# Will this change to a Trainium2 kernel pass its check?

The kernel runs 4 model parts in a row (falcon, t5enc, olmo, t5dec) on the 8 cores of one Trainium2 chip. It is written with Tile and Bass and kept as a source tree under src/, which a build step joins into one file. The check builds it, runs it in the instruction-level simulator with the race detector on, and compares the outputs with a reference. The source before the change passes.

## The change

~~~diff
--- a/src/common/columns.py
+++ b/src/common/columns.py
@@ -1,5 +1,6 @@
 from src.common import norms
 from src.common.dims import ACT, ALU, BF, CORES, D, F32, GROUP, KT, P
+from src.common.exchange import LANES
 from src.common.proj import COLUMN, accumulate
 FLIGHT = 6.5
 def gather(k, spot, own, squares=None, skip=0):
@@ -10,7 +11,7 @@
         every = k.put("squares", [CORES, n], F32, skip=n * 4)
         outs.append(every[:])
     k.lanes[0] += 1
-    with k.tc.collective(replica_groups=GROUP, shared_outs=outs, sems=len(outs), stream=(k.channel, "columns", k.lanes[0] % 2)) as cc:
+    with k.tc.collective(replica_groups=GROUP, shared_outs=outs, sems=len(outs), stream=(k.channel, "columns", k.lanes[0] % LANES)) as cc:
         inc = cc.remote_dma_broadcast_einops(full[:], own.rearrange("p m t -> p (m t)"), remote_sem=cc.sems[0], repeat="R p f -> S p R f")
         if squares is not None:
             cc.remote_dma_broadcast_einops(every[:], squares, remote_sem=cc.sems[1], repeat="R p f -> S (R p) f")
@@ -22,7 +23,7 @@
     _, count, n = own.shape
     full = k.put(spot, [P, CORES, count * n], BF, skip)
     k.lanes[0] += 1
-    with k.tc.collective(replica_groups=GROUP, shared_outs=[full[:]], sems=1, stream=(k.channel, "columns", k.lanes[0] % 2)) as cc:
+    with k.tc.collective(replica_groups=GROUP, shared_outs=[full[:]], sems=1, stream=(k.channel, "columns", k.lanes[0] % LANES)) as cc:
         inc = cc.remote_dma_broadcast_einops(full[:], own.rearrange("p m t -> p (m t)"), remote_sem=cc.sems[0], repeat="R p f -> S p R f")
         cc.wait_inc(cc.sems[0], inc, acquire=[full[:]])
     return full[:].rearrange("p r (j t) -> p r j t", j=count)
--- a/src/common/exchange.py
+++ b/src/common/exchange.py
@@ -10,7 +10,7 @@
     ht = k.put(spot, [P, CORES, count * BLOCK], BF)
     gather(k, ht, hown, [(lo * BLOCK, min(lo + step, count) * BLOCK) for lo in range(0, count, step)])
     return ht
-LANES = 3
+LANES = 4
 def scatter_rows(k, dst, src):
     k.lanes[0] += 1
     with k.tc.collective(replica_groups=GROUP, shared_outs=[dst], sems=1, stream=(k.channel, k.lanes[0] % LANES)) as cc:
--- a/src/common/flip.py
+++ b/src/common/flip.py
@@ -3,7 +3,7 @@
     rows, size = part.rows, part.size
     hown = k.put("hown", [P, part.count, KT, SHARE], BF, skip=part.first * KT * SHARE * 2)
     source = xn[rows, :].rearrange("r (k p) -> r k p" if natural else "r (p k) -> r k p", k=KT)
-    banks = k.ring(k.banks[2:4])
+    banks = k.ring(k.banks[-2:])
     spread = lambda v, half: v[:, half * 8 : half * 8 + 8].unsqueeze(1).unsqueeze(3).to_broadcast([P, part.count, 8, SHARE])
     for half in range(2):
         flat = banks.next([P, 8, size], BF)
--- a/src/common/partial.py
+++ b/src/common/partial.py
@@ -39,8 +39,10 @@
             if len(self.arriving) > 1:
                 yield from self.adds(banks)
     def finish(self, banks):
+        wait = FLIGHT
         while self.arriving:
-            yield idle(FLIGHT, True)
+            yield idle(wait, True)
+            wait = 3.0
             for _, us, _ in self.adds(banks):
                 yield busy(us, True)
 
--- a/src/common/parts.py
+++ b/src/common/parts.py
@@ -20,6 +20,7 @@
         return [(s, min(2, self.last - s)) for s in range(self.first, self.last, 2)]
 ALL = Part(0, 8)
 FALCON_MAIN, FALCON_TAIL = Part(0, 6), Part(6, 8)
+NEXT_MAIN = FALCON_MAIN
 ENC_MAIN, ENC_TAIL = Part(4, 6), Part(0, 4)
 OLMO, DEC = Part(4, 6), Part(4, 5)
 
--- a/src/common/plan.py
+++ b/src/common/plan.py
@@ -28,8 +28,8 @@
     "yrow": _at((ROWS + 16 * KB, 4, "start o_out")),
     "kc": _all(CROSS, 4 * KB),
     "vc": _all(CROSS + 4 * KB, 4 * KB),
-    "ht": _at((HT, 32, "start f_attn"), (HT, 24, "f_out e_qkv"), (HT, 8, "e_out o_qkv")),
-    "ht2": _at((HT + 24 * KB, 8, "f_out e_in"), (HT + 8 * KB, 16, "e_out o_qkv")),
+    "ht": _at((HT, 24, "start e_attn"), (HT, 8, "e_out o_qkv")),
+    "ht2": _at((HT + 24 * KB, 8, "start e_in"), (HT + 8 * KB, 16, "e_out o_qkv")),
     "xt": _at((HT + 24 * KB, 8, "o_in o_mlp"), (HT + 24 * KB, 8, "d_in d_mlp")),
     "mixf": _at((HT, 8, "o_attn o_out"), (HT, 4, "d_self d_cross")),
     "yf": _at((HT + 8 * KB, 8, "o_out o_mlp"), (HT + 4 * KB, 4, "d_self d_mlp")),
@@ -47,7 +47,7 @@
     "qt": _heads(QKV, QKV + 9 * KB),
     "kt": _heads(QKV + 4 * KB, QKV + 10 * KB),
     "v": _heads(QKV + 8 * KB, QKV + 11 * KB),
-    "vt": _at((QKV + 12 * KB, 4, "f_qkv f_qkv"), (QKV + 12 * KB, 4, "e_qkv e_qkv")),
+    "vt": _at((QKV + 12 * KB, 4, "f_qkv f_out"), (QKV + 12 * KB, 4, "e_qkv e_qkv")),
     "hid": _at((QKV, 12, "f_mlp f_mlp"), (QKV, 4, "e_mlp e_mlp"), (QKV, 4, "o_mlp o_mlp"), (QKV, 4, "d_mlp d_mlp")),
     "hid2": _at((QKV + 12 * KB, 4, "f_mlp e_in"), (QKV + 4 * KB, 5, "e_mlp o_out")),
     "memt": _at((WORK, 16, "start f_qkv")),
@@ -83,6 +83,6 @@
     def __init__(self, scores, probs, mix, proj):
         self.scores, self.probs, self.mix, self.proj = scores, probs, mix, proj
 WIDE = AttentionBanks((0, 2), (4, 5), 6, (7,))
-def narrow(half):
-    return AttentionBanks(half[:1], half[2:3], half[3], half)
+TAIL_HIGH = AttentionBanks((4, 6), (2,), 3, HIGH)
+TAIL_LOW = AttentionBanks((0, 2), (4,), 5, LOW)
 
--- a/src/common/show.py
+++ b/src/common/show.py
@@ -4,7 +4,7 @@
 def steps(k, x, out, blocks, after=None):
     if after:
         yield until(lambda: after.done)
-    flips = k.ring(k.banks[2:4])
+    flips = k.ring(k.banks[-2:])
     for b in blocks:
         rows = k.put("orow", [P, D], BF)
         for half in range(2):
--- a/src/falcon/layer.py
+++ b/src/falcon/layer.py
@@ -1,13 +1,15 @@
-from src.common import norms, publish, residual, rows
+from src.common import flip, norms, publish, residual, rows
 from src.common.attention import Attention
-from src.common.chains import Side, fork, idle, join
+from src.common.chains import Side, busy, fork, idle, join
 from src.common.dims import BF, D, F32, P
+from src.common.exchange import BLOCK, gather_blocks
 from src.common.heads_out import HeadsOut
 from src.common.parts import ALL, FALCON_MAIN, FALCON_TAIL
-from src.common.plan import HIGH, LOW, WIDE, narrow
-from src.common.renew import normed
-from src.falcon import alibi, mlp, qkv
+from src.common.plan import HIGH, LOW, TAIL_HIGH, WIDE
+from src.common.renew import GATHER, NORM, normed
+from src.falcon import alibi, mlp
 from src.falcon import config as c
+from src.falcon.qkv import Qkv
 def inputs(k):
     x = rows.load_own(k, k.ins["falcon_x"])
     vecs = k.vectors.load("falcon", "g_a b_a b_q b_k b_v")
@@ -20,26 +22,27 @@
     k = k.at("f_in", HIGH, "main")
     yield fork(memory)
     yield idle(8.0)
-    ht = yield from normed(k, x, ALL, norms.layer_norm, c.EPS, vecs["g_a"], vecs["b_a"])
+    ht, ht2 = yield from all_normed(k, x, vecs)
     k.consts.more()
     k = k.at("f_qkv", LOW)
     gap = alibi.band(k)
     soon()
-    q, keys, v = yield from qkv.steps(k, ht, vecs)
+    qkv = Qkv(k, vecs)
+    yield from qkv.steps(k, ht, FALCON_MAIN)
     yield join(memory)
     k = k.at("f_attn", LOW)
     mixt, x1 = k.put("mixt", [P, 2, c.TOKENS], BF), k.put("x", [P, D], F32)
     bias = lambda i: lambda n, count: (k.consts.pick[32 * n : 32 * n + 2, i, 0:count], bias_rows[32 * n : 32 * n + 2, :])
     def attention(here, part, banks):
         out = HeadsOut(here, part, mixt, here.stream.use("falcon.w_o"), residual.add_to(here, x, x1), here.ring(banks.proj), bias(0))
-        return out, Attention(here, banks, c.HEAD, q, keys, v, lambda qb: qb + 1, lambda h, qb: alibi.of_block(gap, h, qb), 1.0, out.done)
+        return out, Attention(here, banks, c.HEAD, qkv.q, qkv.keys, qkv.v, lambda qb: qb + 1, lambda h, qb: alibi.of_block(gap, h, qb), 1.0, out.done)
     out, heads = attention(k, FALCON_MAIN, WIDE)
     yield from out.beside(heads.steps(FALCON_MAIN.blocks))
     y = k.shared["y0"] = k.put("yrow", [P, D], BF)
     adds = Side(tail_adds(k, Side(tail_mlp(k, x1, vecs, bias))))
-    before = Side(tail_attention(k, attention, adds))
+    before = Side(tail_attention(k, qkv, ht2, attention, adds))
     yield fork(before)
-    k = k.at("f_out", LOW)
+    k = k.at("f_out", LOW[:2])
     yield from out.rest(k.ring())
     ht = yield from normed(k, x1, FALCON_MAIN, norms.layer_norm, c.EPS, vecs["g_m"], vecs["b_m"])
     yield join(before)
@@ -48,9 +51,21 @@
     partial, banks = yield from mlp.steps(k, ht, FALCON_MAIN, "hid", vecs, residual.add_to(k, x1, y), bias(1), adds)
     yield from partial.finish(banks)
     return y, k.shared["tail mlp"]
-def tail_attention(k, attention, adds):
+def all_normed(k, x, vecs):
+    xn = k.put("xn", [P, D], BF)
+    norms.layer_norm(k, x, xn, ALL.rows, c.EPS)
+    yield idle(NORM, True)
+    hown = flip.rows_to_channels(k, xn, ALL, vecs["g_a"], vecs["b_a"])
+    yield busy(1.5)
+    split = FALCON_MAIN.count * BLOCK
+    ht = gather_blocks(k, "ht", hown[:, 0:split], FALCON_MAIN.count)
+    ht2 = gather_blocks(k, "ht2", hown[:, split:], FALCON_TAIL.count)
+    yield idle(GATHER)
+    return ht, ht2
+def tail_attention(k, qkv, ht, attention, adds):
     k = k.at("f_out", HIGH, "tail")
-    out, heads = attention(k, FALCON_TAIL, narrow(HIGH))
+    yield from qkv.steps(k, ht, FALCON_TAIL)
+    out, heads = attention(k, FALCON_TAIL, TAIL_HIGH)
     yield from heads.steps(FALCON_TAIL.blocks)
     yield from out.flush()
     k.shared["tail"] = out
--- a/src/falcon/qkv.py
+++ b/src/falcon/qkv.py
@@ -1,20 +1,21 @@
 from src.common import flip, proj
 from src.common.dims import ALU, BF, HEADS_DIM, P
-from src.common.parts import ALL
 from src.falcon import config as c
-def steps(k, ht, vecs):
-    q, keys, vt = (k.put(spot, [P, 2, c.TOKENS], BF) for spot in ("qt", "kt", "vt"))
-    v = k.put("v", [P, c.BLOCKS, HEADS_DIM], BF)
-    banks, flips = k.ring(k.banks[0:3]), k.ring(k.banks[3:4])
-    def biased(out, bias, scale, tokens):
-        def done(m, psum):
-            k.dve.tensor_scalar(out=out[:, m, tokens], in0=psum[:], scalar1=bias[:, m : m + 1], scalar2=scale, op0=ALU.add, op1=ALU.mult)
-        return done
-    for chunk in ALL.chunks(4):
-        tokens = ALL.tokens(chunk)
-        for name, out, scale in (("v", vt, 1.0), ("q", q, c.SCALE), ("k", keys, 1.0)):
-            w = k.stream.use("falcon.w_" + name)
-            yield from proj.transposed(k, w, range(2), ht, chunk, biased(out, vecs["b_" + name], scale, tokens), banks)
-        flip.columns_to_rows(k, vt, v, tokens, flips)
-    return q, keys, v
+class Qkv:
+    def __init__(self, k, vecs):
+        self.vecs = vecs
+        self.q, self.keys, self.vt = (k.put(spot, [P, 2, c.TOKENS], BF) for spot in ("qt", "kt", "vt"))
+        self.v = k.put("v", [P, c.BLOCKS, HEADS_DIM], BF)
+    def steps(self, k, ht, part):
+        banks, flips = k.ring(k.banks[:-1]), k.ring(k.banks[-1:])
+        def biased(out, bias, scale, tokens):
+            def done(m, psum):
+                k.dve.tensor_scalar(out=out[:, m, tokens], in0=psum[:], scalar1=bias[:, m : m + 1], scalar2=scale, op0=ALU.add, op1=ALU.mult)
+            return done
+        for chunk in part.chunks(4):
+            tokens = part.tokens(chunk)
+            for name, out, scale in (("v", self.vt, 1.0), ("q", self.q, c.SCALE), ("k", self.keys, 1.0)):
+                w = k.stream.use("falcon.w_" + name)
+                yield from proj.transposed(k, w, range(2), ht, chunk, biased(out, self.vecs["b_" + name], scale, tokens), banks)
+            flip.columns_to_rows(k, self.vt, self.v, tokens, flips)
 
--- a/src/olmo/layer.py
+++ b/src/olmo/layer.py
@@ -3,12 +3,13 @@
 from src.common.chains import Side, busy, fork, idle, join
 from src.common.dims import ACT, ALU, BF, F32, KT, P
 from src.common.parts import OLMO
-from src.common.plan import HIGH, LOW, narrow
+from src.common.plan import HIGH, LOW, AttentionBanks
 from src.common.renew import as_is
 from src.common.wide_glu import WideGlu
 from src.olmo import qkv
 from src.olmo import config as c
 from src.olmo.config import Columns
+MAIN_HIGH = AttentionBanks((4, 5), (6,), 7, ())
 def main(k, x, before, vecs, late):
     k = k.at("o_in", HIGH, "main")
     xt = yield from as_is(k, x, OLMO)
@@ -20,7 +21,7 @@
     mixt = k.put("mixt", [P, 2, c.TOKENS], BF)
     def done(qb, flat):
         k.copy(mixt[:, :, qb * P : (qb + 1) * P], flat[:])
-    heads = Attention(k, narrow(HIGH), c.HEAD, q, keys, v, lambda qb: qb + 1, lambda h, qb: k.consts.causal[:, (1 - qb) * P :], c.SCALE, done)
+    heads = Attention(k, MAIN_HIGH, c.HEAD, q, keys, v, lambda qb: qb + 1, lambda h, qb: k.consts.causal[:, (1 - qb) * P :], c.SCALE, done)
     yield from heads.steps(OLMO.blocks)
     mixed = columns.gather(k, "mixf", mixt[:])
     yield fork(Side(publish.steps(k, x, OLMO, k.outs[1], "y1_main"), True))
--- a/src/t5enc/layer.py
+++ b/src/t5enc/layer.py
@@ -4,11 +4,13 @@
 from src.common.dims import ACT, BF, D, F32, P
 from src.common.heads_out import HeadsOut
 from src.common.parts import ENC_MAIN, ENC_TAIL, FALCON_MAIN
-from src.common.plan import HIGH, LOW, narrow
+from src.common.plan import HIGH, LOW, TAIL_LOW, AttentionBanks
 from src.common.renew import normed
-from src.t5enc import bias, qkv
+from src.t5enc import bias
 from src.t5enc import config as c
+from src.t5enc.qkv import Qkv
 TILES = c.OWN_HIDDEN // P
+MAIN_HIGH = AttentionBanks((4, 0), (6, 2), 7, HIGH)
 def main(k, x, before, flat, vecs, late):
     k = k.at("e_in", HIGH, "main")
     ht = yield from normed(k, x, FALCON_MAIN, norms.rms_norm, c.EPS, vecs["g_a"])
@@ -16,13 +18,14 @@
     k = k.at("e_qkv", HIGH)
     yield fork(Side(publish.steps(k, x, FALCON_MAIN, k.outs[0], "y0_main"), True))
     band = bias.band(k, flat)
-    q, keys, v = yield from qkv.steps(k, ht)
+    qkv = Qkv(k)
+    yield from qkv.steps(k, ht)
     k = k.at("e_attn", HIGH)
     mixt, x1 = k.put("mixt", [P, 2, c.TOKENS], BF), k.put("x", [P, D], F32)
     def attention(here, part, banks):
         out = HeadsOut(here, part, mixt, here.stream.use("t5enc.w_o"), residual.add_to(here, x, x1), here.ring(banks.proj))
-        return out, Attention(here, banks, c.HEAD, q, keys, v, lambda qb: c.BLOCKS, lambda h, qb: bias.of_block(band, h, qb), 1.0, out.done)
-    out, heads = attention(k, ENC_MAIN, narrow(HIGH))
+        return out, Attention(here, banks, c.HEAD, qkv.q, qkv.keys, qkv.v, lambda qb: c.BLOCKS, lambda h, qb: bias.of_block(band, h, qb), 1.0, out.done)
+    out, heads = attention(k, ENC_MAIN, MAIN_HIGH)
     yield from heads.steps(ENC_MAIN.blocks)
     y = k.shared["y1"] = k.put("yrow", [P, D], BF)
     down = Side(tail_down(k))
@@ -30,7 +33,7 @@
     adds = Side(tail_adds(k, after))
     before = Side(tail_attention(k, attention, adds))
     yield fork(before)
-    k = k.at("e_out", HIGH)
+    k = k.at("e_out", HIGH[2:])
     yield from out.rest(k.ring())
     ht = yield from normed(k, x1, ENC_MAIN, norms.rms_norm, c.EPS, vecs["g_m"])
     yield join(before)
@@ -46,7 +49,7 @@
     return glu.Glu(k, ACT.Gelu_apprx_tanh, TILES, ht, part, spot, residual.add_to(k, x1, y), glu.weights(k, "t5enc"))
 def tail_attention(k, attention, adds):
     k = k.at("e_out", LOW, "tail")
-    out, heads = attention(k, ENC_TAIL, narrow(LOW))
+    out, heads = attention(k, ENC_TAIL, TAIL_LOW)
     yield from heads.steps(ENC_TAIL.blocks)
     yield from out.flush()
     k.shared["tail"] = out
--- a/src/t5enc/qkv.py
+++ b/src/t5enc/qkv.py
@@ -2,21 +2,22 @@
 from src.common.dims import ALU, BF, HEADS_DIM, P
 from src.common.parts import FALCON_MAIN
 from src.t5enc import config as c
-def steps(k, ht):
-    q, keys, vt = (k.put(spot, [P, 2, c.TOKENS], BF) for spot in ("qt", "kt", "vt"))
-    v = k.put("v", [P, c.BLOCKS, HEADS_DIM], BF)
-    banks, flips = k.ring(k.banks[0:3]), k.ring(k.banks[3:4])
-    def scaled(out, scale, tokens):
+class Qkv:
+    def __init__(self, k):
+        self.q, self.keys, self.vt = (k.put(spot, [P, 2, c.TOKENS], BF) for spot in ("qt", "kt", "vt"))
+        self.v = k.put("v", [P, c.BLOCKS, HEADS_DIM], BF)
+    def project(self, k, name, ht, chunk, banks):
+        out, scale, tokens = {"q": (self.q, c.SCALE), "k": (self.keys, 1.0), "v": (self.vt, 1.0)}[name] + (FALCON_MAIN.tokens(chunk),)
         def done(m, psum):
             if scale == 1.0:
                 k.copy(out[:, m, tokens], psum[:])
             else:
                 k.dve.tensor_scalar(out=out[:, m, tokens], in0=psum[:], scalar1=scale, scalar2=None, op0=ALU.mult)
-        return done
-    for chunk in FALCON_MAIN.chunks(4):
-        tokens = FALCON_MAIN.tokens(chunk)
-        for name, out, scale in (("v", vt, 1.0), ("q", q, c.SCALE), ("k", keys, 1.0)):
-            yield from proj.transposed(k, k.stream.use("t5enc.w_" + name), range(2), ht, chunk, scaled(out, scale, tokens), banks)
-        flip.columns_to_rows(k, vt, v, tokens, flips)
-    return q, keys, v
+        yield from proj.transposed(k, k.stream.use("t5enc.w_" + name), range(2), ht, chunk, done, banks)
+    def steps(self, k, ht):
+        banks, flips = k.ring(k.banks[:-1]), k.ring(k.banks[-1:])
+        for chunk in FALCON_MAIN.chunks(4):
+            for name in "vqk":
+                yield from self.project(k, name, ht, chunk, banks)
+            flip.columns_to_rows(k, self.vt, self.v, FALCON_MAIN.tokens(chunk), flips)
 
~~~

## Review

No result stands before this one. The change moves ht, ht2 and vt windows in src/common/plan.py, lane counts, and PSUM bank sets. What does the memory plan place at each offset and until which phase?

~~~text
$ cat -n src/common/plan.py | sed -n '1,80p'
1	KB = 1024
2	STAGES = (
3	    "start f_in f_qkv f_attn f_out f_mlp e_in e_qkv e_attn e_out e_mlp "
4	    "o_in o_qkv o_attn o_out o_mlp d_in d_self d_cross d_mlp"
5	).split()
6	CONST, ROWS, CROSS, HT, QKV, WORK, Y, STREAM, TOP = (n * KB for n in (0, 6, 26, 34, 66, 82, 123, 147, 207))
7	def _all(offset, size):
8	    return [(offset, size, "start", "d_mlp")]
9	def _at(*places):
10	    return [(offset, int(size * KB), *when.split()) for offset, size, when in places]
11	def _attn(offset, size):
12	    return _at(*((offset, size, when) for when in ("f_attn f_out", "e_attn e_out", "o_attn o_attn", "d_self d_cross")))
13	def _heads(offset, small):
14	    return _at((offset, 4, "f_qkv f_out"), (offset, 4, "e_qkv e_out"), (small, 1, "o_qkv o_attn"), (small, 1, "d_self d_cross"))
15	SPOTS = {
16	    "ident": _all(CONST, 256),
17	    "sel": _all(CONST + 256, 2048),
18	    "pick": _all(CONST + 2304, 128),
19	    "ones": _all(CONST + 2432, 256),
20	    "causal": _all(CONST + 2688, 512),
21	    "eps": _all(CONST + 3200, 32),
22	    "vecs": _all(CONST + 3232, 992),
23	    "onesf": _all(CONST + 4224, 512),
24	    "stat": _all(CONST + 4736, 1408),
25	    "x": _at((ROWS, 8, "start o_out")),
26	    "xn": _at((ROWS + 8 * KB, 4, "start o_out")),
27	    "hown": _at((ROWS + 12 * KB, 4, "start o_out")),
28	    "yrow": _at((ROWS + 16 * KB, 4, "start o_out")),
29	    "kc": _all(CROSS, 4 * KB),
30	    "vc": _all(CROSS + 4 * KB, 4 * KB),
31	    "ht": _at((HT, 32, "start f_attn"), (HT, 24, "f_out e_qkv"), (HT, 8, "e_out o_qkv")),
32	    "ht2": _at((HT + 24 * KB, 8, "f_out e_in"), (HT + 8 * KB, 16, "e_out o_qkv")),
33	    "xt": _at((HT + 24 * KB, 8, "o_in o_mlp"), (HT + 24 * KB, 8, "d_in d_mlp")),
34	    "mixf": _at((HT, 8, "o_attn o_out"), (HT, 4, "d_self d_cross")),
35	    "yf": _at((HT + 8 * KB, 8, "o_out o_mlp"), (HT + 4 * KB, 4, "d_self d_mlp")),
36	    "x1t": _at((HT + 16 * KB, 8, "o_out d_in")),
37	    "hidf": _at((Y, 24, "o_mlp o_mlp"), (Y, 12, "d_mlp d_mlp")),
38	    "hidf2": _at((HT, 8, "o_mlp o_mlp")),
39	    "squared": _at((QKV + 9 * KB, 4, "o_out o_out"), (ROWS, 4, "o_mlp d_mlp")),
40	    "squares": _at((QKV + 13 * KB, 2, "o_out o_out"), (ROWS + 4 * KB, 2, "o_mlp d_mlp")),
41	    "scale": _at((QKV + 15 * KB, 1, "o_out o_out"), (ROWS + 6 * KB, 1, "o_mlp d_mlp")),
42	    "own": _at((QKV, 1, "o_out o_out"), (ROWS + 8 * KB, 1, "o_mlp d_mlp")),
43	    "own2": _at((ROWS + 9 * KB, 2, "d_in d_mlp")),
44	    "temp": _at((WORK + 24 * KB, 8, "o_out o_out"), (ROWS + 12 * KB, 4, "o_mlp d_in")),
45	    "orow": _at((ROWS + 16 * KB, 4, "d_in d_mlp")),
46	    "h": _at((HT + 8 * KB, 4, "d_in d_mlp")),
47	    "qt": _heads(QKV, QKV + 9 * KB),
48	    "kt": _heads(QKV + 4 * KB, QKV + 10 * KB),
49	    "v": _heads(QKV + 8 * KB, QKV + 11 * KB),
50	    "vt": _at((QKV + 12 * KB, 4, "f_qkv f_qkv"), (QKV + 12 * KB, 4, "e_qkv e_qkv")),
51	    "hid": _at((QKV, 12, "f_mlp f_mlp"), (QKV, 4, "e_mlp e_mlp"), (QKV, 4, "o_mlp o_mlp"), (QKV, 4, "d_mlp d_mlp")),
52	    "hid2": _at((QKV + 12 * KB, 4, "f_mlp e_in"), (QKV + 4 * KB, 5, "e_mlp o_out")),
53	    "memt": _at((WORK, 16, "start f_qkv")),
54	    "memt2": _at((Y, 16, "start f_qkv")),
55	    "mrow": _at((QKV, 16, "start f_in")),
56	    "s": _attn(WORK, 8),
57	    "p": _attn(WORK + 8 * KB, 4),
58	    "pt": _attn(WORK + 12 * KB, 4),
59	    "mix": _attn(WORK + 16 * KB, 1),
60	    "mixt": _at(*((WORK + 20 * KB, 4, when) for when in ("f_attn f_out", "e_attn e_out", "o_attn o_attn", "d_self d_cross"))),
61	    "band": _at((WORK + 24 * KB, 16, "start f_out"), (WORK + 24 * KB, 12, "e_qkv e_out")),
62	    "rope": _at((WORK + 24 * KB, 8, "o_in o_qkv")),
63	    "turned": _at((WORK + 32 * KB, 4, "o_qkv o_qkv")),
64	    "spin": _at((QKV + 12 * KB, 4, "o_qkv o_qkv")),
65	    "junk": _at((QKV, 1, "o_qkv o_qkv")),
66	    "brow": _at((WORK + 40 * KB, 1, "start e_in")),
67	    "gate": _at(*((WORK + 36 * KB, 4, when) for when in ("e_mlp o_out", "o_mlp d_mlp"))),
68	    "ysend": _at((Y + 16 * KB, 8, "start o_out")),
69	    "yrecv": _at((Y, 16, "f_attn o_out")),
70	    "stream": _all(STREAM, TOP - STREAM),
71	    "early": _at((WORK, 24, "f_mlp e_qkv"), (WORK, 24, "e_mlp o_qkv"), (WORK, 24, "o_out d_in")),
72	    "late": _at((WORK + 24 * KB, 8, "f_mlp e_in")),
73	}
74	def check():
75	    at = {s: i for i, s in enumerate(STAGES)}
76	    live = [(name, o, o + n, at[a], at[b]) for name, spots in SPOTS.items() for o, n, a, b in spots]
77	    for i, (name, lo, hi, a, b) in enumerate(live):
78	        assert lo % 32 == 0 and hi <= TOP and a <= b, name
79	        for other, lo2, hi2, a2, b2 in live[:i]:
80	            assert hi <= lo2 or hi2 <= lo or b < a2 or b2 < a, f"{name} and {other} share bytes"
~~~

The plan gives ht and ht2 now-separated windows and vt 4 KB from QKV + 12 KB; the new entries keep ht at HT to e_attn and ht2 at HT + 24 KB to e_in. Which files does src hold, so that each side of a hazard can be opened?

~~~text
$ wc -l src/*
    1 src/NAME
  206 src/build.py
   31 src/common/arena.py
   63 src/common/attention.py
   52 src/common/chains.py
   68 src/common/columns.py
   35 src/common/consts.py
   14 src/common/dims.py
   18 src/common/exchange.py
   32 src/common/first.py
   32 src/common/flip.py
   28 src/common/glu.py
   33 src/common/heads_out.py
   33 src/common/kernel.py
    5 src/common/loads.py
   21 src/common/norms.py
   45 src/common/partial.py
   24 src/common/parts.py
   87 src/common/plan.py
   26 src/common/proj.py
   14 src/common/publish.py
   21 src/common/renew.py
    9 src/common/residual.py
   12 src/common/rows.py
    7 src/common/shards.py
   25 src/common/show.py
   22 src/common/softmax.py
   71 src/common/stream.py
   24 src/common/vectors.py
   39 src/common/wide_glu.py
   17 src/falcon/alibi.py
   17 src/falcon/config.py
   71 src/falcon/layer.py
   23 src/falcon/mlp.py
   19 src/falcon/qkv.py
    9 src/main.py
   28 src/olmo/config.py
   62 src/olmo/layer.py
   61 src/olmo/qkv.py
   48 src/schedule.py
   21 src/t5dec/config.py
   82 src/t5dec/layer.py
   40 src/t5dec/memory.py
   16 src/t5enc/bias.py
   18 src/t5enc/config.py
   70 src/t5enc/layer.py
   21 src/t5enc/qkv.py
 1721 total
~~~

Possible hazards: PSUM banks shared by two chains, ht and vt bytes. The change's main user of stages is the falcon layer. In which order are falcon's put calls, forks and joins made before the change?

~~~text
$ cat -n src/falcon/layer.py | sed -n '1,71p'
1	from src.common import norms, publish, residual, rows
2	from src.common.attention import Attention
3	from src.common.chains import Side, fork, idle, join
4	from src.common.dims import BF, D, F32, P
5	from src.common.heads_out import HeadsOut
6	from src.common.parts import ALL, FALCON_MAIN, FALCON_TAIL
7	from src.common.plan import HIGH, LOW, WIDE, narrow
8	from src.common.renew import normed
9	from src.falcon import alibi, mlp, qkv
10	from src.falcon import config as c
11	def inputs(k):
12	    x = rows.load_own(k, k.ins["falcon_x"])
13	    vecs = k.vectors.load("falcon", "g_a b_a b_q b_k b_v")
14	    k.vectors.start(k.act)
15	    vecs |= k.vectors.load("falcon", "g_m b_m b_up")
16	    bias_rows = k.vectors.bias_rows(["falcon_b_o", "falcon_b_down"])
17	    k.vectors.start(k.pool)
18	    return x, vecs, bias_rows
19	def main(k, x, vecs, bias_rows, memory, soon, late):
20	    k = k.at("f_in", HIGH, "main")
21	    yield fork(memory)
22	    yield idle(8.0)
23	    ht = yield from normed(k, x, ALL, norms.layer_norm, c.EPS, vecs["g_a"], vecs["b_a"])
24	    k.consts.more()
25	    k = k.at("f_qkv", LOW)
26	    gap = alibi.band(k)
27	    soon()
28	    q, keys, v = yield from qkv.steps(k, ht, vecs)
29	    yield join(memory)
30	    k = k.at("f_attn", LOW)
31	    mixt, x1 = k.put("mixt", [P, 2, c.TOKENS], BF), k.put("x", [P, D], F32)
32	    bias = lambda i: lambda n, count: (k.consts.pick[32 * n : 32 * n + 2, i, 0:count], bias_rows[32 * n : 32 * n + 2, :])
33	    def attention(here, part, banks):
34	        out = HeadsOut(here, part, mixt, here.stream.use("falcon.w_o"), residual.add_to(here, x, x1), here.ring(banks.proj), bias(0))
35	        return out, Attention(here, banks, c.HEAD, q, keys, v, lambda qb: qb + 1, lambda h, qb: alibi.of_block(gap, h, qb), 1.0, out.done)
36	    out, heads = attention(k, FALCON_MAIN, WIDE)
37	    yield from out.beside(heads.steps(FALCON_MAIN.blocks))
38	    y = k.shared["y0"] = k.put("yrow", [P, D], BF)
39	    adds = Side(tail_adds(k, Side(tail_mlp(k, x1, vecs, bias))))
40	    before = Side(tail_attention(k, attention, adds))
41	    yield fork(before)
42	    k = k.at("f_out", LOW)
43	    yield from out.rest(k.ring())
44	    ht = yield from normed(k, x1, FALCON_MAIN, norms.layer_norm, c.EPS, vecs["g_m"], vecs["b_m"])
45	    yield join(before)
46	    k = k.at("f_mlp", LOW)
47	    late(k)
48	    partial, banks = yield from mlp.steps(k, ht, FALCON_MAIN, "hid", vecs, residual.add_to(k, x1, y), bias(1), adds)
49	    yield from partial.finish(banks)
50	    return y, k.shared["tail mlp"]
51	def tail_attention(k, attention, adds):
52	    k = k.at("f_out", HIGH, "tail")
53	    out, heads = attention(k, FALCON_TAIL, narrow(HIGH))
54	    yield from heads.steps(FALCON_TAIL.blocks)
55	    yield from out.flush()
56	    k.shared["tail"] = out
57	    yield fork(adds)
58	def tail_adds(k, after):
59	    k = k.at("f_out", HIGH, "tail")
60	    k.shared["tail mlp"] = after
61	    yield from k.shared["tail"].rest(k.ring())
62	    yield fork(after)
63	def tail_mlp(k, x1, vecs, bias):
64	    k = k.at("f_out", HIGH, "tail")
65	    ht = yield from normed(k, x1, FALCON_TAIL, norms.layer_norm, c.EPS, vecs["g_m"], vecs["b_m"], "ht2")
66	    k = k.at("f_mlp", LOW)
67	    partial, banks = yield from mlp.steps(k, ht, FALCON_TAIL, "hid2", vecs, residual.add_to(k, x1, k.shared["y0"]), bias(1))
68	    yield fork(Side(tail_end(k, partial, banks), True))
69	def tail_end(k, partial, banks):
70	    yield from partial.finish(banks)
71	    yield from publish.steps(k, k.shared["y0"], FALCON_TAIL, k.outs[0], "y0_tail")
~~~

With falcon's w_q, w_k and w_v now used after w_o, how does the stream track weight tiles and their overwriting?

~~~text
$ cat -n src/common/stream.py | sed -n '1,71p'
1	from src.common import plan
2	from src.common.arena import size_of
3	from src.common.dims import BF, P
4	from src.common.loads import SHORT, burst
5	UNIT = 8 * plan.KB
6	SEMS = 12
7	class Weight:
8	    def __init__(self, cut, per_unit, tiles):
9	        self.cut, self.per_unit, self.tiles = cut, per_unit, tiles
10	    def part(self, kt, lo, hi):
11	        if self.cut == "tiles":
12	            return self.tiles[kt // self.per_unit][:, kt % self.per_unit, lo:hi]
13	        unit = lo // self.per_unit
14	        return self.tiles[unit][:, kt, lo - unit * self.per_unit : hi - unit * self.per_unit]
15	class Stream:
16	    def __init__(self, k, queue):
17	        self.k, self.queue = k, queue
18	        self.room = plan.SPOTS["stream"][0][1]
19	        self.head, self.weights, self.turn = 0, {}, 0
20	        self.sems = [k.tc.alloc_semaphore(f"stream{i}") for i in range(SEMS)]
21	    def send(self, k, loads):
22	        skips = {}
23	        for key, source, cut, spot in loads:
24	            if spot == "rewind":
25	                self.head, spot = 0, "stream"
26	            if len(source.shape) == 4:
27	                self.weights[key] = self._unit(k, source, spot, skips)
28	                continue
29	            _, k_tiles, n = source.shape
30	            count, size = (k_tiles, n) if cut == "tiles" else (n, k_tiles)
31	            per_unit = min(count, UNIT // (size * size_of(BF)))
32	            tiles = []
33	            for lo in range(0, count, per_unit):
34	                hi = min(lo + per_unit, count)
35	                view = source[:, lo:hi, :] if cut == "tiles" else source[:, :, lo:hi]
36	                place = spot(lo // per_unit) if callable(spot) else spot
37	                tiles.append(self._unit(k, view, place, skips))
38	            self.weights[key] = Weight(cut, per_unit, tiles)
39	    def _unit(self, k, source, spot, skips):
40	        shape = list(source.shape)
41	        size = size_of(BF)
42	        for n in shape[1:]:
43	            size *= n
44	        if spot == "stream":
45	            if self.head + size > self.room:
46	                self.head = 0
47	            skip, self.head = self.head, self.head + size
48	        else:
49	            skip = skips.get(spot, 0)
50	            skips[spot] = skip + size
51	        tile = k.put(spot, shape, BF, skip)
52	        if len(shape) == 4:
53	            moves = [(tile[:, :, j, :], source[:, :, j, :]) for j in range(shape[2])]
54	        elif source.ap[1][0] == shape[2] or shape[2] * size_of(BF) <= SHORT:
55	            moves = [(tile[:], source)]
56	        else:
57	            moves = [(tile[:, j, :], source[:, j, :]) for j in range(shape[1])]
58	        self.load(tile, moves)
59	        return tile
60	    def load(self, tile, moves):
61	        sem = self.sems[self.turn % SEMS]
62	        self.turn += 1
63	        burst(self.k, self.queue, sem, [tile], moves)
64	    def has(self, key):
65	        return key in self.weights
66	    def use(self, key):
67	        return self.weights[key]
68	def by_channel(w):
69	    return w[:, :].rearrange("(p k) n -> p k n", p=P)
70	def by_row(w):
71	    return w[:, :].rearrange("(k p) n -> p k n", p=P)
~~~

The list names src/schedule.py. Does it fix an order of the weight loads that the tail's later use of falcon's w_q, w_k and w_v would contradict?

~~~text
$ cat -n src/schedule.py | sed -n '1,48p'
1	from concourse import mybir
2	from src.common.chains import Driver, Side
3	from src.common.consts import Consts
4	from src.common.dims import BF, HEADS_DIM, P
5	from src.common.kernel import Kernel
6	from src.common.vectors import Vectors
7	from src.falcon import config as falcon_config
8	from src.falcon import layer as falcon
9	from src.olmo import config as olmo_config
10	from src.olmo import layer as olmo
11	from src.t5dec import config as t5dec_config
12	from src.t5dec import layer as t5dec
13	from src.t5dec import memory
14	from src.t5enc import bias
15	from src.t5enc import config as t5enc_config
16	from src.t5enc import layer as t5enc
17	ORDERED = {mybir.EngineType.PE, mybir.EngineType.Activation, mybir.EngineType.DVE, mybir.EngineType.Pool}
18	def run(tc, ins, outs):
19	    with tc.sbuf_pool(name="arena", bufs=1) as sbuf, tc.psum_pool(name="banks", bufs=1) as psum, tc.manual_schedule(engines=ORDERED):
20	        driver = Driver()
21	        driver.run(program(Kernel(tc, ins, outs, sbuf, psum)))
22	def program(k):
23	    ins = k.ins
24	    send = lambda here, prefix, loads: k.stream.send(here, [(f"{prefix}.{key}", *rest) for key, *rest in loads])
25	    k.consts, k.vectors = Consts(k), Vectors(k)
26	    k.sends, k.receives = k.slots("ysend", 4096, 2), k.at("f_attn").slots("yrecv", 8192, 2)
27	    k.shared.update(kc=k.put("kc", [P, 2, t5dec_config.MEMORY], BF), vc=k.put("vc", [P, memory.BLOCKS, HEADS_DIM], BF))
28	    own = falcon.inputs(k.at("f_in"))
29	    slots = k.slots("mrow", 4096, 4)
30	    first = memory.rows_in(k, range(4), slots)
31	    send(k, "t5dec", t5dec_config.memory_loads(ins))
32	    others = memory.rows_in(k, range(4, memory.BLOCKS), slots)
33	    send(k, "falcon", falcon_config.loads(ins))
34	    load = k.vectors.load
35	    enc_vecs, olmo_vecs, dec_vecs = load("t5enc", "g_a g_m"), load("olmo", "g_a2 g_m2"), load("t5dec", "g_a g_c g_m", True)
36	    flat = bias.skewed(k)
37	    def soon():
38	        k.vectors.start(k.pool)
39	        bias.skew(k, flat)
40	    def in_falcon(here):
41	        send(here, "falcon", falcon_config.late_loads(ins))
42	        send(here, "t5enc", t5enc_config.loads(ins))
43	    def in_t5enc(here):
44	        send(here, "olmo", olmo_config.loads(ins))
45	    y, tail = yield from falcon.main(k, *own, Side(memory.steps(k, first + others)), soon, in_falcon)
46	    y, tail = yield from t5enc.main(k, y, tail, flat, enc_vecs, in_t5enc)
47	    y, last = yield from olmo.main(k, y, tail, olmo_vecs, lambda here: send(here, "t5dec", t5dec_config.loads(ins)))
48	    yield from t5dec.main(k, y, last, dec_vecs)
~~~

The change gives AttentionBanks two places of scores in falcon's tail and other sets elsewhere. How many banks does one score tile cover, and how do the rings walk over them?

~~~text
$ cat -n src/common/attention.py | sed -n '1,63p'
1	from src.common.chains import busy
2	from src.common.dims import ALU, BANK, BF, F32, HEADS_DIM, P
3	from src.common.softmax import Softmax
4	class Attention:
5	    def __init__(self, k, banks, e, q, keys, v, key_blocks, band, scale, done):
6	        self.k, self.e, self.q, self.keys, self.v, self.key_blocks, self.band, self.scale, self.done = k, e, q, keys, v, key_blocks, band, scale, done
7	        self.soft, self.heads = Softmax(k), HEADS_DIM // e
8	        self.scores, self.flips, self.mix_bank = k.ring(banks.scores), k.ring(banks.probs), banks.mix
9	        self.pts, self.mixes, self.inverses = k.slots("pt", 2048, 2), k.slots("mix", 512, 2), k.slots("stat", 32, 4, 640)
10	        self.shifts, self.probs, self.ready, self.total, self.out, self.mixed = {}, {}, {}, {}, {}, []
11	    def steps(self, blocks):
12	        work = [(qb, h) for qb in blocks for h in range(self.heads)]
13	        for i in range(len(work) + 3):
14	            if i < len(work):
15	                self._score(*work[i])
16	            if 0 < i <= len(work):
17	                self._weigh(*work[i - 1])
18	            while self.mixed:
19	                self._hand_on(self.mixed.pop())
20	            if 1 < i <= len(work) + 1:
21	                self._flip(*work[i - 2])
22	            if i > 2:
23	                self._mix(*work[i - 3])
24	            yield busy(0.2 + 0.19 * self.key_blocks(work[min(i, len(work) - 1)][0]))
25	        self._hand_on(self.mixed.pop())
26	    def _score(self, qb, h):
27	        k, e, n = self.k, self.e, self.key_blocks(qb)
28	        m, row, keys = h * e // P, h * e % P, n * P
29	        s = self.scores.next([P, keys], F32)
30	        for lo in range(0, keys, BANK):
31	            hi = min(lo + BANK, keys)
32	            k.pe.matmul(s[:, lo:hi], lhsT=self.q[row : row + e, m, qb * P : (qb + 1) * P], rhs=self.keys[row : row + e, m, lo:hi], start=True, stop=True)
33	        if h == 0:
34	            self.total[qb] = self.soft.sums(self.heads)
35	        self.shifts[qb, h] = self.soft.shifted(s, keys, self.band(h, qb), self.scale) if self.band else self.soft.plain(s, keys)
36	    def _weigh(self, qb, h):
37	        self.probs[qb, h] = self.soft.exponentials(*self.shifts.pop((qb, h)), self.total[qb][:, h : h + 1])
38	    def _flip(self, qb, h):
39	        k, p, n = self.k, self.probs.pop((qb, h)), self.key_blocks(qb)
40	        flat, pt = self.flips.next([P, n, P], BF), self.pts.next([P, n, P], BF)
41	        for j in range(n):
42	            k.pe.transpose(out=flat[:, j, :], in_=p[:, j * P : (j + 1) * P], identity=k.consts.ident[:])
43	        k.copy(pt[:], flat[:])
44	        self.ready[qb, h] = pt
45	    def _mix(self, qb, h):
46	        k, e, pt, n = self.k, self.e, self.ready.pop((qb, h)), self.key_blocks(qb)
47	        if h == 0:
48	            self.out[qb] = k.arena.bank(self.mix_bank, [P, HEADS_DIM], F32)
49	        out = self.out[qb]
50	        for j in range(n):
51	            k.pe.matmul(out[:, h * e : (h + 1) * e], lhsT=pt[:, j, :], rhs=self.v[:, j, h * e : (h + 1) * e], start=j == 0, stop=j == n - 1)
52	        if h == self.heads - 1:
53	            inverse, mix = self.inverses.next([P, self.heads], F32), self.mixes.next([P, HEADS_DIM], BF)
54	            k.dve.reciprocal(inverse[:], self.total[qb][:])
55	            weigh = inverse[:].unsqueeze(2).to_broadcast([P, self.heads, e])
56	            k.dve.tensor_tensor(out=mix[:].rearrange("p (h e) -> p h e", e=e), in0=out[:].rearrange("p (h e) -> p h e", e=e), in1=weigh, op=ALU.mult)
57	            self.mixed.append((qb, mix))
58	    def _hand_on(self, mixed):
59	        k, (qb, mix) = self.k, mixed
60	        flat = self.flips.next([P, 2, P], BF)
61	        for m in range(2):
62	            k.pe.transpose(out=flat[:, m, :], in_=mix[:, m * P : (m + 1) * P], identity=k.consts.ident[:])
63	        self.done(qb, flat)
~~~

The change also replaces the encoder's bank sets at e_out with HIGH[2:] and TAIL_LOW. Which chains of the encoder are live together, and on which banks?

~~~text
$ cat -n src/t5enc/layer.py | sed -n '1,70p'
1	from src.common import glu, norms, publish, residual
2	from src.common.attention import Attention
3	from src.common.chains import Side, fork, join, until
4	from src.common.dims import ACT, BF, D, F32, P
5	from src.common.heads_out import HeadsOut
6	from src.common.parts import ENC_MAIN, ENC_TAIL, FALCON_MAIN
7	from src.common.plan import HIGH, LOW, narrow
8	from src.common.renew import normed
9	from src.t5enc import bias, qkv
10	from src.t5enc import config as c
11	TILES = c.OWN_HIDDEN // P
12	def main(k, x, before, flat, vecs, late):
13	    k = k.at("e_in", HIGH, "main")
14	    ht = yield from normed(k, x, FALCON_MAIN, norms.rms_norm, c.EPS, vecs["g_a"])
15	    yield join(before)
16	    k = k.at("e_qkv", HIGH)
17	    yield fork(Side(publish.steps(k, x, FALCON_MAIN, k.outs[0], "y0_main"), True))
18	    band = bias.band(k, flat)
19	    q, keys, v = yield from qkv.steps(k, ht)
20	    k = k.at("e_attn", HIGH)
21	    mixt, x1 = k.put("mixt", [P, 2, c.TOKENS], BF), k.put("x", [P, D], F32)
22	    def attention(here, part, banks):
23	        out = HeadsOut(here, part, mixt, here.stream.use("t5enc.w_o"), residual.add_to(here, x, x1), here.ring(banks.proj))
24	        return out, Attention(here, banks, c.HEAD, q, keys, v, lambda qb: c.BLOCKS, lambda h, qb: bias.of_block(band, h, qb), 1.0, out.done)
25	    out, heads = attention(k, ENC_MAIN, narrow(HIGH))
26	    yield from heads.steps(ENC_MAIN.blocks)
27	    y = k.shared["y1"] = k.put("yrow", [P, D], BF)
28	    down = Side(tail_down(k))
29	    after = Side(tail_mlp(k, x1, vecs, down))
30	    adds = Side(tail_adds(k, after))
31	    before = Side(tail_attention(k, attention, adds))
32	    yield fork(before)
33	    k = k.at("e_out", HIGH)
34	    yield from out.rest(k.ring())
35	    ht = yield from normed(k, x1, ENC_MAIN, norms.rms_norm, c.EPS, vecs["g_m"])
36	    yield join(before)
37	    k = k.at("e_mlp", HIGH)
38	    late(k)
39	    main_mlp = mlp(k, ht, ENC_MAIN, "hid", x1, y)
40	    yield from main_mlp.up()
41	    yield join(adds)
42	    yield from main_mlp.down()
43	    yield from main_mlp.rows.finish(main_mlp.banks)
44	    return y, (after, down)
45	def mlp(k, ht, part, spot, x1, y):
46	    return glu.Glu(k, ACT.Gelu_apprx_tanh, TILES, ht, part, spot, residual.add_to(k, x1, y), glu.weights(k, "t5enc"))
47	def tail_attention(k, attention, adds):
48	    k = k.at("e_out", LOW, "tail")
49	    out, heads = attention(k, ENC_TAIL, narrow(LOW))
50	    yield from heads.steps(ENC_TAIL.blocks)
51	    yield from out.flush()
52	    k.shared["tail"] = out
53	    yield fork(adds)
54	def tail_adds(k, after):
55	    k = k.at("e_out", LOW, "tail")
56	    yield from k.shared["tail"].rest(k.ring())
57	    yield fork(after)
58	def tail_mlp(k, x1, vecs, down):
59	    k = k.at("e_out", LOW, "tail")
60	    ht = yield from normed(k, x1, ENC_TAIL, norms.rms_norm, c.EPS, vecs["g_m"], None, "ht2")
61	    k = k.at("e_mlp", LOW)
62	    yield until(lambda: k.stream.has("t5enc.w_down"))
63	    both = k.shared["tail mlp"] = mlp(k, ht, ENC_TAIL, "hid2", x1, k.shared["y1"])
64	    yield from both.up()
65	    yield fork(down)
66	def tail_down(k):
67	    mlp = k.shared["tail mlp"]
68	    yield from mlp.down()
69	    yield from mlp.rows.finish(mlp.banks)
70	    yield fork(Side(publish.steps(k.at("e_mlp", LOW, "publish"), k.shared["y1"], ENC_TAIL, k.outs[1], "y1_tail", lambda: "decoder" in k.shared), True))
~~~

The change also alters finish in src/common/partial.py. Where do the row groups, adds and finish of PartialRows place bank tiles and lane sends, and what is FLIGHT's role?

~~~text
$ cat -n src/common/partial.py | sed -n '1,45p'
1	from src.common.chains import busy, idle
2	from src.common.dims import BANK, BF, D, F32, P, SHARE
3	from src.common.exchange import scatter_rows
4	from src.common.proj import COLUMN, accumulate
5	FLIGHT = 10.0
6	class PartialRows:
7	    def __init__(self, k, part, lhs, w, k_tiles, take, bias=None):
8	        self.k, self.part, self.lhs, self.w, self.k_tiles, self.take, self.bias = k, part, lhs, w, k_tiles, take, bias
9	        self.arriving = []
10	    def groups(self, pair, banks):
11	        k, (first, count) = self.k, pair
12	        got = k.receives.next([P, count, D], BF)
13	        for j in range(count):
14	            piece = k.sends.next([P, D], BF)
15	            for n in range(D // BANK):
16	                out = banks.next([P, BANK], F32)
17	                accumulate(k, out[:], [(self.lhs(i, first + j), self.w.part(i, n * BANK, (n + 1) * BANK)) for i in range(self.k_tiles)])
18	                k.copy(piece[:, n * BANK : (n + 1) * BANK], out[:])
19	                if n == D // BANK - 1:
20	                    scatter_rows(k, got[:, j, :], piece[:])
21	                    if j == count - 1:
22	                        self.arriving.append((pair, got))
23	                yield busy(self.k_tiles * BANK * COLUMN)
24	    def adds(self, banks):
25	        k, ((first, count), got) = self.k, self.arriving.pop(0)
26	        rows = slice(first * SHARE, (first + count) * SHARE)
27	        for n in range(D // BANK):
28	            cols = slice(n * BANK, (n + 1) * BANK)
29	            out = banks.next([P, BANK], F32)
30	            terms = [(k.consts.sel[:, first + j, rows], got[:, j, cols]) for j in range(count)]
31	            if self.bias is not None:
32	                terms.append(self.bias(n, SHARE * count))
33	            accumulate(k, out[rows, :], terms)
34	            self.take(rows, cols, out)
35	            yield busy(len(terms) * BANK * COLUMN)
36	    def run(self, banks):
37	        for pair in self.part.pairs():
38	            yield from self.groups(pair, banks)
39	            if len(self.arriving) > 1:
40	                yield from self.adds(banks)
41	    def finish(self, banks):
42	        while self.arriving:
43	            yield idle(FLIGHT, True)
44	            for _, us, _ in self.adds(banks):
45	                yield busy(us, True)
~~~

PartialRows puts got in one of two receive slots in lines 10 to 25 and reads it in adds. In falcon's mlp, what orders the tail's adds against the receive slots that the main part takes next?

~~~text
$ cat -n src/falcon/mlp.py | sed -n '1,23p'
1	from src.common import proj
2	from src.common.chains import join, until
3	from src.common.dims import ACT, BF, P
4	from src.common.partial import PartialRows
5	from src.falcon import config as c
6	TILES = c.OWN_HIDDEN // P
7	def steps(k, ht, part, spot, vecs, take, bias, first=None):
8	    w_up = k.stream.use("falcon.w_up")
9	    hid = k.put(spot, [P, TILES, part.count * P], BF)
10	    banks = k.ring()
11	    for chunk in part.chunks(4):
12	        tokens = slice(chunk[0] * P, chunk[1] * P)
13	        def gelu(m, psum):
14	            k.act.activation(out=hid[:, m, tokens], in_=psum[:], func=ACT.Gelu_apprx_tanh, bias=vecs["b_up"][:, m : m + 1], scale=1.0)
15	        yield from proj.transposed(k, w_up, range(TILES), ht, chunk, gelu, banks)
16	    yield until(lambda: k.stream.has("falcon.w_down"))
17	    if first:
18	        yield join(first)
19	    w_down = k.stream.use("falcon.w_down")
20	    lhs = lambda i, slot: hid[:, i, (slot - part.first) * P : (slot - part.first + 1) * P]
21	    rows = PartialRows(k, part, lhs, w_down, TILES, take, bias)
22	    yield from rows.run(banks)
23	    return rows, banks
~~~

Does proj.transposed hold a bank tile over a yield, and does it index ht by a chunk relative to the part?

~~~text
$ cat -n src/common/proj.py | sed -n '1,26p'
1	from src.common.chains import busy
2	from src.common.dims import BF, CORES, F32, KT, P, SHARE
3	COLUMN = 1 / 1950
4	def gathered(ht):
5	    return ht[:].rearrange("p r (b k t) -> p r b k t", k=KT, t=SHARE)
6	def moving(ht, chunk, kt):
7	    return gathered(ht)[:, :, chunk[0] : chunk[1], kt, :].rearrange("p r b t -> p b r t")
8	def in_order(k, ht, count):
9	    out = k.put("xt", [P, KT, count * P], BF)
10	    for b in range(count):
11	        view = out[:, :, b * P : (b + 1) * P].rearrange("p k (r t) -> p k r t", r=CORES)
12	        source = gathered(ht)[:, :, b].rearrange("p r k t -> p k r t")
13	        k.dve.tensor_copy(view[:, 0 : KT // 2], source[:, 0 : KT // 2])
14	        k.act.copy(view[:, KT // 2 :], source[:, KT // 2 :])
15	    return out
16	def accumulate(k, out, pairs):
17	    last = len(pairs) - 1
18	    for i, (lhsT, rhs) in enumerate(pairs):
19	        k.pe.matmul(out, lhsT=lhsT, rhs=rhs, start=i == 0, stop=i == last)
20	def transposed(k, w, columns, ht, chunk, done, banks):
21	    n = (chunk[1] - chunk[0]) * P
22	    for m in columns:
23	        out = banks.next([P, n], F32)
24	        accumulate(k, out[:], [(w.part(kt, m * P, (m + 1) * P), moving(ht, chunk, kt)) for kt in range(KT)])
25	        done(m, out)
26	        yield busy(KT * n * COLUMN)
~~~

The tail now projects with ht2, a gather of two blocks only. How do chunks and tokens of FALCON_TAIL count, absolute or from its first block?

~~~text
$ cat -n src/common/parts.py | sed -n '1,24p'
1	from src.common.dims import P, SHARE
2	SLOTS = (2, 3, 4, 5, 0, 1, 6, 7)
3	class Part:
4	    def __init__(self, first, last):
5	        self.first, self.last, self.count = first, last, last - first
6	        self.blocks = SLOTS[first:last]
7	        self.rows = slice(first * SHARE, last * SHARE)
8	        self.size = self.count * SHARE
9	    def chunks(self, most):
10	        out, lo = [], 0
11	        for i in range(1, self.count + 1):
12	            if i == self.count or i - lo == most or self.blocks[i] != self.blocks[i - 1] + 1:
13	                out.append((lo, i))
14	                lo = i
15	        return out
16	    def tokens(self, chunk):
17	        first = self.blocks[chunk[0]] * P
18	        return slice(first, first + (chunk[1] - chunk[0]) * P)
19	    def pairs(self):
20	        return [(s, min(2, self.last - s)) for s in range(self.first, self.last, 2)]
21	ALL = Part(0, 8)
22	FALCON_MAIN, FALCON_TAIL = Part(0, 6), Part(6, 8)
23	ENC_MAIN, ENC_TAIL = Part(4, 6), Part(0, 4)
24	OLMO, DEC = Part(4, 6), Part(4, 5)
~~~

Falcon's weight loads are still unseen. Which weights does src/falcon/config.py place, and does any late load overwrite w_q, w_k or w_v before the tail uses them?

~~~text
$ cat -n src/falcon/config.py | sed -n '1,17p'
1	from src.common.dims import CORES, HEADS_DIM
2	from src.common.shards import spec
3	from src.common.stream import by_channel, by_row
4	TOKENS, BLOCKS, HEAD, HIDDEN = 1024, 8, 64, 8192
5	HEADS = HEADS_DIM // HEAD
6	OWN_HIDDEN = HIDDEN // CORES
7	EPS = 1e-5
8	SCALE = 0.125
9	SHARDS = spec("falcon", columns="w_q w_k w_v w_up", rows="w_o w_down", vector="b_q b_k b_v b_up slope")
10	def loads(ins):
11	    w = lambda name: ins["falcon_" + name]
12	    for name in ("w_q", "w_k", "w_v"):
13	        yield name, by_channel(w(name)), "tiles", "stream"
14	    yield "w_o", by_row(w("w_o")), "tiles", "stream"
15	    yield "w_up", by_channel(w("w_up")), "tiles", "stream"
16	def late_loads(ins):
17	    yield "w_down", by_row(ins["falcon_w_down"]), "tiles", lambda unit: "late" if unit == 3 else "stream"
~~~

The Softmax tiles, the barrier semaphore budget and src/build.py were not read and stay open. Does the changed kernel pass the check?

## Verdict

1. The change delays falcon's q, k, v of blocks 6 and 7 into the tail chain, splits the gather into ht and ht2, moves PSUM banks and adds lanes.
2. Bytes: the new plan gives ht 24 KB at HT and ht2 8 KB at HT + 24 KB; vt ends at f_out, hid2 starts at f_mlp. plan.check finds no overlap on those entries.
3. Content: SLOTS puts blocks 2, 3, 4, 5, 0, 1 in the main part, so causal attention there needs keys 0 to 5; the tail computes 6 and 7 before its attention. transposed indexes ht2 from 0, tokens from 768.
4. Weights: 16 KB decoder memory, 24 KB q, k, v, 8 KB w_o and one 8 KB unit of w_up fill 56 of 60 KB; the fourth w_up unit wraps onto w_q. Its load must now wait for the tail's reads. main reads w_up after join(before), and later loads on that queue are not needed earlier, so no cycle.
5. Banks: in f_out the main chain has 0 and 1, the tail 2 to 7; in e_out the main chain has 6 and 7, the tail 0 to 5. Mix banks 3 and 5 stay private there. Other bank tiles in proj and PartialRows end before a yield.
6. Receive slots: join(before) and join(adds) remain ahead of the main mlp's groups.
7. Open: semaphores for four lanes, Softmax, and the joining of names in build.py. These weigh little; likely passes.

Forecast: passes.

## The check

~~~text
tile_stack_falcon_t5_olmo_t5dec_b.py: 45 modules, 1586 lines
Relative error of output 0 in the simulator: 5.224e-03
Relative error of output 1 in the simulator: 6.659e-03
Relative error of output 2 in the simulator: 7.666e-03
Relative error of output 3 in the simulator: 8.632e-03
1 passed
~~~

## What the pass rests on

The check printed 1 passed. What does Tile's build do when falcon's tail, which the change newly gives two score places of two banks each, keeps its long-lived mix tile in bank 4, the first bank of a score place?

TAIL_HIGH keeps the mix tile in bank 3, apart from score places (4, 6). Attention._mix opens that tile at h == 0 and writes it until the fourth head, three steps later, while _score goes on. In bank 4 the mix tile opens in step i = 3; _score in step 4 takes the first score place again. Its matmuls on PE would wait for the mix tile's release, while the remaining mix matmuls stand behind them on PE in the manual order. The kernel should fail as a cycle of tile slot and engine order at the build.

~~~diff
--- a/src/common/plan.py
+++ b/src/common/plan.py
@@ -83,6 +83,6 @@
     def __init__(self, scores, probs, mix, proj):
         self.scores, self.probs, self.mix, self.proj = scores, probs, mix, proj
 WIDE = AttentionBanks((0, 2), (4, 5), 6, (7,))
-TAIL_HIGH = AttentionBanks((4, 6), (2,), 3, HIGH)
+TAIL_HIGH = AttentionBanks((4, 6), (2,), 4, HIGH)
 TAIL_LOW = AttentionBanks((0, 2), (4,), 5, LOW)
 
~~~

Deadlock at the build: Tile's scheduler refuses the kernel because a PE score matmul of falcon's tail waits for the slot of the mix bank tile in bank 4, whose later matmuls stand behind it.

~~~text
tile_stack_falcon_t5_olmo_t5dec_b.py: 45 modules, 1586 lines
E   concourse.bass_interp.DeadlockException: Deadlock detected!
E   Tile stream_411_2115 (needed by I-8066, InstRemoteWaitInc from src/common/loads.py:3) is waiting for a slot of tag 'offset=191488 bytes=8192 bufs=1 align_bytes=32' of pool 'arena' (bufs=1); all of that tag's slots are held by stream_31_232.
E   Tile stream_416_2142 (needed by I-8091, InstRemoteWaitInc from src/common/loads.py:3) is waiting for a slot of tag 'offset=199680 bytes=8192 bufs=1 align_bytes=32' of pool 'arena' (bufs=1); all of that tag's slots are held by stream_32_238.
E   Tile late_412_2121 (needed by I-8071, InstRemoteWaitInc from src/common/loads.py:3) is waiting for a slot of tag 'offset=108544 bytes=8192 bufs=1 align_bytes=32' of pool 'arena' (bufs=1); live tiles on the bytes of that tag's free slots: band_74_569.
E   Tile stream_417_2148 (needed by I-8096, InstRemoteWaitInc from src/common/loads.py:3) is waiting for a slot of tag 'offset=150528 bytes=7680 bufs=1 align_bytes=32' of pool 'arena' (bufs=1); live tiles on the bytes of that tag's free slots: stream_33_243.
E   Tile stream_418_2153 (needed by I-8101, InstRemoteWaitInc from src/common/loads.py:3) is waiting for a slot of tag 'offset=158208 bytes=7680 bufs=1 align_bytes=32' of pool 'arena' (bufs=1); live tiles on the bytes of that tag's free slots: stream_33_243, stream_34_248.
E   Tile stream_422_2173 (needed by I-8121, InstRemoteWaitInc from src/common/loads.py:3) is waiting for a slot of tag 'offset=186368 bytes=5120 bufs=1 align_bytes=32' of pool 'arena' (bufs=1); live tiles on the bytes of that tag's free slots: stream_410_2109.
E   Tile stream_419_2158 (needed by I-8106, InstRemoteWaitInc from src/common/loads.py:3) is waiting for a slot of tag 'offset=165888 bytes=5120 bufs=1 align_bytes=32' of pool 'arena' (bufs=1); live tiles on the bytes of that tag's free slots: stream_34_248, stream_35_253.
E   Tile stream_420_2163 (needed by I-8111, InstRemoteWaitInc from src/common/loads.py:3) is waiting for a slot of tag 'offset=171008 bytes=7680 bufs=1 align_bytes=32' of pool 'arena' (bufs=1); live tiles on the bytes of that tag's free slots: stream_35_253, stream_409_2103.
E   Tile stream_421_2168 (needed by I-8116, InstRemoteWaitInc from src/common/loads.py:3) is waiting for a slot of tag 'offset=178688 bytes=7680 bufs=1 align_bytes=32' of pool 'arena' (bufs=1); live tiles on the bytes of that tag's free slots: stream_409_2103, stream_410_2109.
E   Tile bank_361_1889 (needed by I-1890, InstMatmult from src/common/attention.py:32) is waiting for a slot of tag 'offset=8192 bytes=4096 bufs=1 align_bytes=32' of pool 'banks' (bufs=1); live tiles on the bytes of that tag's free slots: bank_356_1848.
E   If the tiles on a line above must be live at the same time, raise bufs= for their tag or give some of them another tag.
E   If tiles on the same bytes must be live at the same time, give one of them other bytes, for example with offset= or a larger ring window.
Core 0 deadlocked waiting for tile slot stream_411_2115 (space=SB, bytes=1048576, tag=Some("offset=191488 bytes=8192 bufs=1 align_bytes=32_arena_95")) in I-8066
Core 0 deadlocked waiting for tile slot stream_416_2142 (space=SB, bytes=1048576, tag=Some("offset=199680 bytes=8192 bufs=1 align_bytes=32_arena_95")) in I-8091
Core 0 deadlocked waiting for tile slot late_412_2121 (space=SB, bytes=1048576, tag=Some("offset=108544 bytes=8192 bufs=1 align_bytes=32_arena_95")) in I-8071
Core 0 deadlocked waiting for tile slot stream_417_2148 (space=SB, bytes=983040, tag=Some("offset=150528 bytes=7680 bufs=1 align_bytes=32_arena_95")) in I-8096
Core 0 deadlocked waiting for tile slot stream_418_2153 (space=SB, bytes=983040, tag=Some("offset=158208 bytes=7680 bufs=1 align_bytes=32_arena_95")) in I-8101
Core 0 deadlocked waiting for tile slot stream_422_2173 (space=SB, bytes=655360, tag=Some("offset=186368 bytes=5120 bufs=1 align_bytes=32_arena_95")) in I-8121
Core 0 deadlocked waiting for tile slot stream_419_2158 (space=SB, bytes=655360, tag=Some("offset=165888 bytes=5120 bufs=1 align_bytes=32_arena_95")) in I-8106
Core 0 deadlocked waiting for tile slot stream_420_2163 (space=SB, bytes=983040, tag=Some("offset=171008 bytes=7680 bufs=1 align_bytes=32_arena_95")) in I-8111
Core 0 deadlocked waiting for tile slot stream_421_2168 (space=SB, bytes=983040, tag=Some("offset=178688 bytes=7680 bufs=1 align_bytes=32_arena_95")) in I-8116
Core 0 deadlocked waiting for tile slot bank_361_1889 (space=PSUM, bytes=524288, tag=Some("offset=8192 bytes=4096 bufs=1 align_bytes=32_banks_98")) in I-1890
(cores stuck: [0]; every core's waits and its program are in check.log)
1 failed
~~~

## Why

The passing kernel keeps the mix tile of falcon's tail in bank 3, while its score tiles start at banks 4 and 6 (TAIL_HIGH in src/common/plan.py). Attention._mix in src/common/attention.py opens the mix tile at the first head and writes it until the last, while _score goes on taking tiles. With only the mix bank changed to 4, the build deadlocked: bank_361_1889, needed by the score matmul of line 32 at offset 8192, waited for bytes of the live bank_356_1848. That run bears out this bank choice alone. The runs do not isolate the split of ht and ht2, the other bank sets, the later reads of w_q, or the four lanes. In these runs the mix tile on a score bank failed, and outside the score tiles' banks it held.

Read before the verdict: src/common/plan.py:1-80, src/falcon/layer.py:1-71, src/common/stream.py:1-71, src/schedule.py:1-48, src/common/attention.py:1-63, src/t5enc/layer.py:1-70, src/common/partial.py:1-45, src/falcon/mlp.py:1-23, src/common/proj.py:1-26, src/common/parts.py:1-24, src/falcon/config.py:1-17.
